# Will this change to a Trainium2 kernel pass its check?

The kernel runs 3 model parts in a row (unet, rnnt, qwen05) on the 8 cores of one Trainium2 chip. It is written with Tile and Bass and kept as a source tree under src/, which a build step joins into one file. The check builds it, runs it in the instruction-level simulator with the race detector on, and compares the outputs with a reference. The source before the change passes.

## The change

~~~diff
--- a/src/common/exchange.py
+++ b/src/common/exchange.py
@@ -1,12 +1,14 @@
+from src.common.order import behind
 from src.common.shapes import CORES
 ALL = [list(range(CORES))]
-def gather(k, dst, src, pattern, stream="main", **sizes):
-    _send(k, dst, src, stream, sizes, repeat=pattern)
+def gather(k, dst, src, pattern, stream="main", after=None, **sizes):
+    _send(k, dst, src, stream, sizes, after, repeat=pattern)
 def scatter(k, dst, src, pattern, stream="main", **sizes):
-    _send(k, dst, src, stream, sizes, rearrange=pattern)
-def _send(k, dst, src, stream, sizes, **word):
+    _send(k, dst, src, stream, sizes, None, rearrange=pattern)
+def _send(k, dst, src, stream, sizes, after, **word):
     with k.tc.collective(replica_groups=ALL, shared_outs=[dst], sems=1, stream=stream) as cc:
         (recv,) = cc.sems
         inc = cc.remote_dma_broadcast_einops(dst, src, remote_sem=recv, sizes=sizes or None, **word)
+        behind(k, cc.last_trigger.ins, after)
         cc.wait_inc(recv, inc, acquire=[dst])
 
--- a/src/common/output.py
+++ b/src/common/output.py
@@ -1,5 +1,4 @@
 from src.common.exchange import gather
-from src.common.order import queued
 from src.common.shapes import BF16, CORES, P, RUN
 class Rows:
     def __init__(self, k, n, part, own, ch):
@@ -11,12 +10,11 @@
         for t in range(tiles):
             k.nc.tensor.transpose(ps[:, t, :], y[:, t, :], k.consts.ident[:])
         k.nc.vector.tensor_copy(self.rows[:], ps[:].rearrange("p t c -> p (t c)"))
-    def send(self):
+    def send(self, after=None):
         self.every = self.k.nc.dram_tensor(self.name, [self.own // RUN, CORES, RUN, self.ch], BF16)
-        gather(self.k, self.every[:, :, :, :], self.rows[:], "R (i s) c -> S i R s c", stream="rows", s=RUN)
-    def store(self, engine, after=None):
+        gather(self.k, self.every[:, :, :, :], self.rows[:], "R (i s) c -> S i R s c", stream="rows", after=after, s=RUN)
+    def store(self, engine):
         first = self.own * CORES * int(self.part or 0)
         out = self.k.outs[self.n][first : first + self.own * CORES, :].rearrange("(i r s) c -> i r s c", r=CORES, s=RUN)
-        dma = engine.dma_start(out=out, in_=self.every[:, :, :, :])
-        queued(self.k, dma.ins, after)
+        engine.dma_start(out=out, in_=self.every[:, :, :, :])
 
--- a/src/qwen/attention.py
+++ b/src/qwen/attention.py
@@ -18,14 +18,14 @@
         self.mix, self.p, self.tot, self.pt = k.sb(f"q_mix{h}", [P, PER, OWN], BF16), {}, {}, {}
     def scores(self, i, g):
         k, nc, h, part = self.k, self.k.nc, self.h, slice(g * D, g * D + D)
-        w, ps = h * EACH + i, k.ps("qs_ps", [ROWS, WINDOWS, CORES, RUN], bank=4 + g)
+        w, ps = h * EACH + i, k.ps("qs_ps", [ROWS, WINDOWS, CORES, RUN], bank=4 - 2 * i + g)
         heads = self.q[part, i].rearrange("p m s -> p (m s)")
         for b in range(h + 1):
             n = EACH if b < h else i + 1
             nc.tensor.matmul(ps[:, b * EACH : b * EACH + n], lhsT=heads, rhs=self.keys[b][part, :n], start=b == 0, stop=False, skip_group_check=True)
         nc.tensor.matmul(ps[:, w], lhsT=self.spread, rhs=self.mask, start=False, stop=True, skip_group_check=True)
-        self.p[i, g] = k.sb(f"qp{g}", [ROWS, WINDOWS * P], BF16)
-        self.tot[i, g] = exponents(k, "qw", ps[:, : w + 1].rearrange("q i r s -> q (i r s)"), self.p[i, g][:, : (w + 1) * P], g)
+        self.p[i, g] = k.sb(f"qp{h}{i}{g}", [ROWS, WINDOWS * P], BF16)
+        self.tot[i, g] = exponents(k, "qw", ps[:, : w + 1].rearrange("q i r s -> q (i r s)"), self.p[i, g][:, : (w + 1) * P], f"{i}{g}")
     def turned(self, i, g):
         k = self.k
         k.nc.vector.reciprocal(out=self.tot[i, g][:], in_=self.tot[i, g][:])
@@ -46,11 +46,14 @@
         for i in range(EACH):
             for g in range(GROUPS):
                 self.scores(i, g)
-            yield
+        yield
+        for i in range(EACH):
             for g in range(GROUPS):
                 self.turned(i, g)
+            if i:
+                self.mixed(i - 1)
             yield
-            self.mixed(i)
+        self.mixed(EACH - 1)
         yield
 def add_attention(k, l, h, x, mix, name):
     nc, out = k.nc, k.sb(name, [P, TILES, OWN], F32)
--- a/src/qwen/feed.py
+++ b/src/qwen/feed.py
@@ -3,11 +3,11 @@
 from src.common.norm import over_rows, over_tiles
 from src.common.shapes import ACT, ALU, BF16, CORES, F32, P
 from src.qwen.config import OWN, TILES, TOKENS, UNIT_TILES
-from src.qwen.project import row_factor
+from src.qwen.project import row_factor, squares_summed
 def spread_rows(k, l, h, x, vec):
     nc, xg, out = k.nc, k.sb(f"q_xg{h}", [P, TILES, OWN], F32), k.sb(f"q_h{h}", [P, TILES, OWN], BF16)
     nc.gpsimd.tensor_tensor(out=xg[:], in0=x[:], in1=over_rows(vec["g_m", l], OWN), op=ALU.mult)
-    factor = row_factor(k, h, x, bank=5)
+    factor = row_factor(k, h, squares_summed(k, h, x, bank=5))
     nc.vector.tensor_tensor(out=out[:], in0=xg[:], in1=over_tiles(factor[:], TILES), op=ALU.mult)
     every = k.sb(f"h_all{h}", [P, CORES, TILES * OWN], BF16)
     gather(k, every[:], out[:].rearrange("p t n -> p (t n)"), "R p f -> S p R f", stream=f"rows_of_{h}")
@@ -26,7 +26,7 @@
         nc.vector.tensor_tensor(out=hid[:size, m, :], in0=gate[:size], in1=flat[:, 1], op=ALU.mult)
         if m == 0:
             k.stream.window(f"units{l}{h}", mm)
-        yield
+        yield mm
 def shares(k, l, h, hid):
     nc, w = k.nc, k.stream[f"qwen_down{l}"]
     part = k.sb(f"part{h}", [P, CORES, TILES * OWN], BF16)
--- a/src/qwen/layer.py
+++ b/src/qwen/layer.py
@@ -7,7 +7,7 @@
 from src.qwen.rows import first_rows, result
 class Qwen:
     def __init__(self, k, pid):
-        self.k, self.x, self.queries, self.every, self.sent, self.parts = k, [None] * HALVES, {}, {}, {}, {}
+        self.k, self.x, self.queries, self.every, self.sent, self.parts, self.first = k, [None] * HALVES, {}, {}, {}, {}, {}
         self.tables = load.Tables(k, pid)
         self.keys, self.values = ([[None] * HALVES for _ in range(LAYERS)] for _ in range(2))
     def prepare(self):
@@ -16,7 +16,9 @@
     def begin(self, h, y1):
         self.x[h] = first_rows(self.k, h, y1)
     def project(self, l, h):
-        self.queries[h], self.every[h] = project_half(self.k, l, h, self.x[h], self.vec, self.tables)
+        if l:
+            self.settle(h)
+        self.queries[h], self.every[h] = yield from project_half(self.k, l, h, self.x[h], self.vec, self.tables)
     def attend(self, l, h):
         k, q, every = self.k, self.queries[h], self.every[h]
         self.keys[l][h], self.values[l][h], first = every, *value_tiles(k, h, every)
@@ -27,9 +29,14 @@
         yield
         self.sent[h] = spread_rows(k, l, h, self.x[h], self.vec)
         yield
+    def side(self, l, h):
+        yield from self.project(l, h)
+        yield from self.attend(l, h)
     def feed(self, l, h):
         hid = self.k.sb(f"hid{h}", [P, len(UNIT_TILES), TOKENS], BF16)
-        yield from units(self.k, l, h, self.sent[h], hid)
+        for mm in units(self.k, l, h, self.sent[h], hid):
+            self.first.setdefault(f"units{l}{h}", mm)
+            yield
         self.parts[h] = yield from shares(self.k, l, h, hid)
     def settle(self, h):
         self.x[h] = add_shares(self.k, h, self.x[h], self.parts[h], f"q_xa{h}")
--- a/src/qwen/plan.py
+++ b/src/qwen/plan.py
@@ -6,11 +6,13 @@
     ITEMS += [(f"{name}{h}", size) for name, size in (
         ("q_xa", 896), ("q_xb", 896), ("q_xg", 896), ("q_sq", 448), ("q_v", 128), ("q_y", 128), ("q_t", 128), ("q_h", 448),
         ("kv_t", 256), ("kv_b", 128), ("k_cos", 128), ("k_sin", 128), ("kv_send", 128), ("kv_all", 1024), ("v_keys", 512),
-        ("q_q", 448), ("q_mix", 448), ("q_pair", 256), ("h_all", 3584), ("hid", 2560), ("qp", 1024), ("qpt", 896), ("qw_max", 32), ("qw_sum", 32), ("gate", 1024), ("rows1", 1280))]
+        ("q_q", 448), ("q_mix", 448), ("q_pair", 256), ("h_all", 3584), ("hid", 2560), ("qp", 1024), ("qpt", 896), ("qw_max0", 32), ("qw_sum0", 32), ("qw_max1", 32), ("qw_sum1", 32), ("gate", 1024), ("rows1", 1280))]
 ITEMS += [("q_f", 896), ("q_b", 448), ("q_cos", 896), ("q_sin", 896)]
 PLAN = lay(*SHARED, [(f"{name}{h}", 3584) for h in range(2) for name in ("part", "parts")]) | lay(*REST, ITEMS)
 for h in range(2):
     PLAN[f"q_out{h}"] = PLAN[f"q_h{h}"]
     PLAN[f"rows2{h}"] = PLAN[f"h_all{h}"]
     PLAN[f"v_flat{h}"] = PLAN[f"q_xg{h}"]
+    for g in range(2):
+        PLAN[f"qp{h}0{g}"], PLAN[f"qp{h}1{g}"] = PLAN[f"qp{g}"], PLAN[f"hid{h}"] + 1024 * g
 
--- a/src/qwen/project.py
+++ b/src/qwen/project.py
@@ -3,13 +3,14 @@
 from src.common.norm import column_sums, over_rows, over_tiles, rsqrt
 from src.common.shapes import ACT, ALU, BF16, CORES, D, F32, P
 from src.qwen.config import CH, EACH, EPS, OWN, PER, RUN, TILES
-def row_factor(k, h, x, bank):
-    nc, sq = k.nc, k.sb(f"q_sq{h}", [P, TILES, OWN], BF16)
-    nc.scalar.activation(out=sq[:], in_=x[:], func=ACT.Square)
-    tot = column_sums(k, "rms_ps", sq, bank)
+def squares_summed(k, h, x, bank):
+    sq = k.sb(f"q_sq{h}", [P, TILES, OWN], BF16)
+    k.nc.scalar.activation(out=sq[:], in_=x[:], func=ACT.Square)
+    return column_sums(k, "rms_ps", sq, bank)
+def row_factor(k, h, tot):
     v, y, t = (k.sb(f"{n}{h}", [P, OWN], F32) for n in ("q_v", "q_y", "q_t"))
-    nc.vector.tensor_scalar(out=v[:], in0=tot[:], scalar1=1.0 / CH, scalar2=EPS, op0=ALU.mult, op1=ALU.add)
-    rsqrt(nc, y[:], v[:], t[:])
+    k.nc.vector.tensor_scalar(out=v[:], in0=tot[:], scalar1=1.0 / CH, scalar2=EPS, op0=ALU.mult, op1=ALU.add)
+    rsqrt(k.nc, y[:], v[:], t[:])
     return y
 def rotate(k, names, x, trig, rot, ps, out, like):
     nc, n = k.nc, x.shape[1]
@@ -18,15 +19,12 @@
     nc.gpsimd.tensor_tensor(out=a[:], in0=x, in1=over_tiles(trig[:, 0], n), op=ALU.mult)
     nc.vector.tensor_tensor(out=b[:], in0=ps, in1=over_tiles(trig[:, 1], n), op=ALU.mult)
     nc.vector.tensor_tensor(out=out, in0=like(a[:]), in1=like(b[:]), op=ALU.add)
-def keys_values(k, l, h, xg, factor, vec, trig, rot):
+def keys_values(k, l, h, ps, factor, vec, trig, rot):
     nc = k.nc
-    ps = k.ps("kv_ps", [P, 2, OWN], bank=5)
-    for n, name in enumerate("kv"):
-        project(nc, ps[:, n, :], k.stream[f"qwen_{name}{l}"], 0, xg)
     t, b, send = k.sb(f"kv_t{h}", [P, 2, OWN], F32), k.sb(f"kv_b{h}", [P, 1, OWN], BF16), k.sb(f"kv_send{h}", [P, 2, OWN], BF16)
     nc.vector.tensor_tensor(out=t[:], in0=ps[:], in1=over_tiles(factor[:], 2), op=ALU.mult)
     nc.vector.tensor_scalar(out=b[:, 0, :], in0=t[:, 0, :], scalar1=vec["b_k", l], scalar2=None, op0=ALU.add)
-    nc.vector.tensor_scalar(out=send[:, 1, :], in0=t[:, 1, :], scalar1=vec["b_v", l], scalar2=None, op0=ALU.add)
+    nc.scalar.activation(out=send[:, 1, :], in_=t[:, 1, :], func=ACT.Identity, bias=vec["b_v", l], scale=1.0)
     rot_ps = k.ps("krot_ps", [P, 1, OWN], bank=6)
     rotate(k, (f"k_cos{h}", f"k_sin{h}"), b[:], trig[:, 0:2], rot, rot_ps[:], send[:, 0:1, :], lambda v: v)
     every = k.sb(f"kv_all{h}", [P, CORES, 2 * OWN], BF16)
@@ -38,12 +36,9 @@
         n = tiles.stop - tiles.start
         k.nc.vector.tensor_tensor(out=f[out, odd : 7 : 2, :], in0=ps[src, tiles, :], in1=over_tiles(factor[src, :], n), op=ALU.mult)
     return f
-def queries(k, l, h, xg, factor, vec, trig, rot):
-    nc, ps = k.nc, k.ps("q_ps", [P, TILES, OWN], bank=7)
-    for m in range(TILES):
-        project(nc, ps[:, m, :], k.stream[f"qwen_q{l}"], m, xg)
+def queries(k, l, h, ps, factor, vec, trig, rot):
     f, b, q = pair_heads(k, ps, factor), k.sb("q_b", [P, PER, OWN], BF16), k.sb(f"q_q{h}", [P, EACH, PER, RUN], BF16)
-    nc.vector.tensor_tensor(out=b[:], in0=f[:], in1=over_rows(vec["b_q", l], OWN), op=ALU.add)
+    k.nc.vector.tensor_tensor(out=b[:], in0=f[:], in1=over_rows(vec["b_q", l], OWN), op=ALU.add)
     rot_ps = k.ps("qrot_ps", [P, PER, OWN], bank=6)
     rotate(k, ("q_cos", "q_sin"), b[:], trig[:, 2:4], rot, rot_ps[:], q[:].rearrange("p i m s -> p m i s"),
            lambda v: v.rearrange("p m (i s) -> p m i s", i=EACH))
@@ -51,8 +46,18 @@
 def project_half(k, l, h, x, vec, tables):
     xg = k.sb(f"q_xg{h}", [P, TILES, OWN], BF16)
     k.nc.vector.tensor_tensor(out=xg[:], in0=x[:], in1=over_rows(vec["g_a", l], OWN), op=ALU.mult)
-    factor = row_factor(k, h, x, bank=7)
+    kv_ps, q_ps = k.ps("kv_ps", [P, 2, OWN], bank=5), k.ps("q_ps", [P, TILES, OWN], bank=7)
+    for n, name in enumerate("kv"):
+        project(k.nc, kv_ps[:, n, :], k.stream[f"qwen_{name}{l}"], 0, xg)
+    tot = squares_summed(k, h, x, bank=4)
+    for m in range(TILES):
+        project(k.nc, q_ps[:, m, :], k.stream[f"qwen_q{l}"], m, xg)
+    factor = row_factor(k, h, tot)
+    yield
     trig = tables.trig[:, :, h * OWN : (h + 1) * OWN]
-    every = keys_values(k, l, h, xg, factor, vec, trig, tables.rot)
-    return queries(k, l, h, xg, factor, vec, trig, tables.rot), every
+    every = keys_values(k, l, h, kv_ps, factor, vec, trig, tables.rot)
+    yield
+    q = queries(k, l, h, q_ps, factor, vec, trig, tables.rot)
+    yield
+    return q, every
 
--- a/src/schedule.py
+++ b/src/schedule.py
@@ -10,6 +10,7 @@
 from src.unet.load import loads as unet_loads
 from src.windows import WINDOWS
 A, B = 0, 1
+WOVEN = "sm sm sm smm sm sm sm sm s"
 def run(k):
     pid = k.nc.partition_id()
     k.stream = Stream(k, unet_loads(k.ins) + rnnt_loads(k.ins) + qwen_loads(k.ins), WINDOWS)
@@ -28,29 +29,22 @@
         rows0.send()
         through(rnnt.finish(A))
         qwen.begin(A, rnnt.y1[A])
-        qwen.project(0, A)
+        through(qwen.project(0, A))
         rnnt.steps(2, 4)
         weave(qwen.attend(0, A), rnnt.finish(B), "ms ms ms ms mmm")
         qwen.begin(B, rnnt.y1[B])
-        qwen.project(0, B)
         rows0.store(k.nc.sync)
-        weave(qwen.feed(0, A), qwen.attend(0, B), "mmm s m s m s m s m s")
+        weave(qwen.feed(0, A), qwen.side(0, B), WOVEN)
         for rows in rnnt.rows:
-            rows.send()
-        qwen.settle(A)
-        qwen.project(1, A)
-        weave(qwen.feed(0, B), qwen.attend(1, A), "mm s m s m s m s m s m s")
+            rows.send(after=qwen.first["units00"])
+        weave(qwen.feed(0, B), qwen.side(1, A), WOVEN)
         for rows in rnnt.rows:
             rows.store(k.nc.sync)
-        qwen.settle(B)
-        qwen.project(1, B)
-        weave(qwen.feed(1, A), qwen.attend(1, B), "mmm s m s m s m s m s")
+        weave(qwen.feed(1, A), qwen.side(1, B), WOVEN)
         qwen.settle(A)
         ends = [qwen.result(A)]
-        chain = qwen.feed(1, B)
-        next(chain)
-        ends[0].send()
-        through(chain)
+        through(qwen.feed(1, B))
+        ends[0].send(after=qwen.first["units11"])
         ends[0].store(k.nc.sync)
         qwen.settle(B)
         ends.append(qwen.result(B))
~~~

## Review

The change moves score tiles to new PSUM banks and new SBUF offsets, weaves projections with the feed and delays sends. Which files make up src, so that the deciding code can be found?

~~~text
$ wc -l src/*
    1 src/NAME
  206 src/build.py
   23 src/common/arena.py
    8 src/common/batch.py
   18 src/common/consts.py
   11 src/common/exchange.py
   52 src/common/groupnorm.py
   11 src/common/kernel.py
    6 src/common/matmul.py
   19 src/common/norm.py
   17 src/common/order.py
   21 src/common/output.py
   28 src/common/section.py
   13 src/common/shapes.py
   14 src/common/softmax.py
   40 src/common/stream.py
   24 src/common/vectors.py
   13 src/common/warm.py
   10 src/common/weave.py
   18 src/main.py
   61 src/qwen/attention.py
   12 src/qwen/config.py
   52 src/qwen/feed.py
   37 src/qwen/layer.py
   59 src/qwen/load.py
   15 src/qwen/plan.py
   57 src/qwen/project.py
   14 src/qwen/rows.py
    9 src/rnnt/config.py
   26 src/rnnt/layer.py
   17 src/rnnt/load.py
   51 src/rnnt/mlp.py
    8 src/rnnt/plan.py
   79 src/rnnt/steps.py
   58 src/schedule.py
   45 src/unet/attention.py
    8 src/unet/config.py
   33 src/unet/layer.py
   25 src/unet/load.py
   12 src/unet/output.py
   11 src/unet/plan.py
   44 src/unet/qkv.py
   68 src/unet/resnet.py
   10 src/windows.py
 1364 total
~~~

The listing named the small helper files in src/common. How does arena.py place memory?

~~~text
$ grep -rnE . src/common/arena.py
1:from src.common.shapes import F32, P, nbytes
2:RING = 0, 154368
3:KEEP = 154368, 158528
4:ACTS = 158528, 212480
5:BANK = 2048
6:def lay(start, end, items):
7:    out, at = {}, start
8:    for name, size in items:
9:        out[name], at = at, at + (size + 31) // 32 * 32
10:    assert at <= end, f"plan needs {at - end} bytes more"
11:    return out
12:class Arena:
13:    def __init__(self, sbuf, psum, plan):
14:        self.sbuf, self.psum, self.plan = sbuf, psum, plan
15:    def sb(self, name, shape, dtype=F32, at=None):
16:        at = self.plan[name] if at is None else at
17:        return self.sbuf.tile(list(shape), dtype, name=name, tag=name, offset=at)
18:    def ps(self, name, shape, bank, dtype=F32):
19:        cols = 1
20:        for n in shape[1:]:
21:            cols *= n
22:        assert shape[0] <= P and bank * BANK + cols * nbytes(dtype) <= 8 * BANK, name
23:        return self.psum.tile(list(shape), dtype, name=name, tag=f"{name}{bank}", offset=bank * BANK)
~~~

The listing gave src/common/order.py 17 lines. What do the helpers behind and queued do with an instruction, and what happens when after is None?

~~~text
$ cat -n src/common/order.py | sed -n '1,17p'
1	from contextlib import contextmanager
2	from concourse import mybir
3	SYNC = mybir.DependencyInfo(mybir.DependencyClass.Sync, mybir.DependencyReason.DATA)
4	QUEUE = mybir.DependencyInfo(mybir.DependencyClass.NoSync, mybir.DependencyReason.SCHED_ONLY)
5	def behind(k, ins, other):
6	    if other is not None:
7	        k.tc.add_manual_dep(ins, other.ins.name, SYNC, reason="held back")
8	def queued(k, ins, other):
9	    if other is not None and not k.by_hand:
10	        k.tc.add_manual_dep(ins, other.ins.name, QUEUE, reason="queued")
11	@contextmanager
12	def by_hand(k):
13	    e = mybir.EngineType
14	    with k.tc.manual_schedule(engines={e.PE, e.Activation, e.DVE, e.SP}):
15	        k.by_hand = True
16	        yield
17	        k.by_hand = False
~~~

The listing gave src/qwen/attention.py 61 lines. Which banks and tiles do scores, turned and mixed use, and in what order are they read and written?

~~~text
$ cat -n src/qwen/attention.py | sed -n '1,61p'
1	from src.common.matmul import accumulate, project
2	from src.common.shapes import ALU, BF16, CORES, D, F32, P
3	from src.common.softmax import divided, exponents, turn
4	from src.qwen.config import EACH, GROUPS, OWN, PER, ROWS, RUN, TILES, WINDOWS
5	def value_tiles(k, h, every):
6	    nc, ps = k.nc, k.ps("vt_ps", [P, EACH, P], bank=6, dtype=BF16)
7	    flat, out = k.sb(f"v_flat{h}", [P, EACH, CORES, RUN], BF16), k.sb(f"v_keys{h}", [P, EACH, P], BF16)
8	    first = nc.gpsimd.tensor_copy(flat[:], every[:, :, 1, :].rearrange("p r (i s) -> p i r s", i=EACH))
9	    for i in range(EACH):
10	        nc.tensor.transpose(ps[:, i, :], flat[:, i].rearrange("p r s -> p (r s)"), k.consts.ident[:])
11	    nc.vector.tensor_copy(out[:], ps[:])
12	    return out, first
13	class Attention:
14	    def __init__(self, k, h, q, keys, values, tables):
15	        self.k, self.h, self.q, self.values = k, h, q, values
16	        self.keys = [every[:, :, 0, :].rearrange("p r (i s) -> p i r s", s=RUN) for every in keys]
17	        self.spread, self.mask = tables.spread[:].rearrange("s m t -> s (m t)"), tables.mask[:].rearrange("s (r t) -> s r t", r=CORES)
18	        self.mix, self.p, self.tot, self.pt = k.sb(f"q_mix{h}", [P, PER, OWN], BF16), {}, {}, {}
19	    def scores(self, i, g):
20	        k, nc, h, part = self.k, self.k.nc, self.h, slice(g * D, g * D + D)
21	        w, ps = h * EACH + i, k.ps("qs_ps", [ROWS, WINDOWS, CORES, RUN], bank=4 + g)
22	        heads = self.q[part, i].rearrange("p m s -> p (m s)")
23	        for b in range(h + 1):
24	            n = EACH if b < h else i + 1
25	            nc.tensor.matmul(ps[:, b * EACH : b * EACH + n], lhsT=heads, rhs=self.keys[b][part, :n], start=b == 0, stop=False, skip_group_check=True)
26	        nc.tensor.matmul(ps[:, w], lhsT=self.spread, rhs=self.mask, start=False, stop=True, skip_group_check=True)
27	        self.p[i, g] = k.sb(f"qp{g}", [ROWS, WINDOWS * P], BF16)
28	        self.tot[i, g] = exponents(k, "qw", ps[:, : w + 1].rearrange("q i r s -> q (i r s)"), self.p[i, g][:, : (w + 1) * P], g)
29	    def turned(self, i, g):
30	        k = self.k
31	        k.nc.vector.reciprocal(out=self.tot[i, g][:], in_=self.tot[i, g][:])
32	        self.pt[i, g] = k.sb(f"qpt{g}", [P, WINDOWS, ROWS], BF16)
33	        turn(k, self.p.pop((i, g)), self.h * EACH + i + 1, k.ps("qpt_ps", [P, WINDOWS, ROWS], bank=6, dtype=BF16), self.pt[i, g],
34	             k.nc.vector.tensor_copy if g else k.nc.scalar.copy)
35	    def mixed(self, i):
36	        k, w = self.k, self.h * EACH + i
37	        ps, pair = k.ps("qmix_ps", [ROWS, GROUPS, D], bank=7), k.sb(f"q_pair{self.h}", [ROWS, GROUPS, D], BF16)
38	        for g in range(GROUPS):
39	            accumulate(k.nc, ps[:, g, :], ((self.pt[i, g][:, j, :], self.values[j // EACH][:, j % EACH, g * D : g * D + D]) for j in range(w + 1)))
40	        for g in range(GROUPS):
41	            divided(k, pair[:, g, :], ps[:, g, :], self.tot[i, g][:])
42	        back = k.ps("qback_ps", [P, ROWS], bank=7, dtype=BF16)
43	        k.nc.tensor.transpose(back[:], pair[:].rearrange("q g d -> q (g d)"), k.consts.ident[:ROWS, :ROWS])
44	        self.last = k.nc.scalar.copy(self.mix[:, :, i * RUN : (i + 1) * RUN], back[:].rearrange("p (m s) -> p m s", m=PER))
45	    def run(self):
46	        for i in range(EACH):
47	            for g in range(GROUPS):
48	                self.scores(i, g)
49	            yield
50	            for g in range(GROUPS):
51	                self.turned(i, g)
52	            yield
53	            self.mixed(i)
54	        yield
55	def add_attention(k, l, h, x, mix, name):
56	    nc, out = k.nc, k.sb(name, [P, TILES, OWN], F32)
57	    ps = k.ps("qo_ps", [P, TILES, OWN], bank=4)
58	    for m in range(TILES):
59	        project(nc, ps[:, m, :], k.stream[f"qwen_o{l}"], m, mix)
60	    nc.vector.tensor_tensor(out=out[:], in0=ps[:], in1=x[:], op=ALU.add)
61	    return out
~~~

The arena places an SBUF tile at its planned (or given) offset with its name as tag, and a PSUM tile at its bank with name and bank as tag; order.py adds manual dependencies, and its by_hand region lists PE, Activation, DVE and SP for the written order. The changed run() would call turned(1) before mixed(0), while line 32 gives both i values the same tile name qpt{g}. The hazards are qpt reuse, qp over hid, the moved score banks, and held-back sends. What sizes and sharing does src/qwen/plan.py give to qpt, qp, hid and the score sums before the change?

~~~text
$ cat -n src/qwen/plan.py | sed -n '1,15p'
1	from src.common.arena import ACTS, lay
2	SHARED = ACTS[0], ACTS[0] + 14976
3	REST = SHARED[1], ACTS[1]
4	ITEMS = []
5	for h in range(2):
6	    ITEMS += [(f"{name}{h}", size) for name, size in (
7	        ("q_xa", 896), ("q_xb", 896), ("q_xg", 896), ("q_sq", 448), ("q_v", 128), ("q_y", 128), ("q_t", 128), ("q_h", 448),
8	        ("kv_t", 256), ("kv_b", 128), ("k_cos", 128), ("k_sin", 128), ("kv_send", 128), ("kv_all", 1024), ("v_keys", 512),
9	        ("q_q", 448), ("q_mix", 448), ("q_pair", 256), ("h_all", 3584), ("hid", 2560), ("qp", 1024), ("qpt", 896), ("qw_max", 32), ("qw_sum", 32), ("gate", 1024), ("rows1", 1280))]
10	ITEMS += [("q_f", 896), ("q_b", 448), ("q_cos", 896), ("q_sin", 896)]
11	PLAN = lay(*SHARED, [(f"{name}{h}", 3584) for h in range(2) for name in ("part", "parts")]) | lay(*REST, ITEMS)
12	for h in range(2):
13	    PLAN[f"q_out{h}"] = PLAN[f"q_h{h}"]
14	    PLAN[f"rows2{h}"] = PLAN[f"h_all{h}"]
15	    PLAN[f"v_flat{h}"] = PLAN[f"q_xg{h}"]
~~~

The plan gives qpt0 and qpt1 896 bytes each, with one place per g and no place per i. How do turn, exponents and divided in src/common/softmax.py name their tiles and which engines read and write the scores?

~~~text
$ cat -n src/common/softmax.py | sed -n '1,14p'
1	from src.common.shapes import ACT, ALU, AX, F32
2	def exponents(k, name, scores, p, slot):
3	    nc, rows = k.nc, scores.shape[0]
4	    low, tot = (k.sb(f"{name}_{n}{slot}", [rows, 1], F32) for n in ("max", "sum"))
5	    nc.vector.tensor_reduce(out=low[:], in_=scores, axis=AX.X, op=ALU.max, negate=True)
6	    nc.scalar.activation(out=p, in_=scores, func=ACT.Exp, bias=low[:], scale=1.0, accum_out=tot[:])
7	    return tot
8	def turn(k, p, blocks, ps, out, copy):
9	    rows = p.shape[0]
10	    for b in range(blocks):
11	        k.nc.tensor.transpose(ps[:, b, :], p[:, b * 128 : b * 128 + 128], k.consts.ident[:rows, :rows])
12	    copy(out[:, :blocks, :], ps[:, :blocks, :])
13	def divided(k, out, mixed, tot):
14	    k.nc.vector.tensor_scalar(out=out, in0=mixed, scalar1=tot, scalar2=None, op0=ALU.mult)
~~~

softmax.py shows turn writing the qpt tile by copy at line 12. Which Tile pages in docs explain pool.tile with offset and the order of allocation and last use?

~~~text
$ grep -rnE 'pool\.tile\(.*offset|`offset=|offset=N|bytes of (an|the) (older|earlier)|manual_schedule' docs
(library or docs, not printed)
~~~

The search pointed to docs/trainium-docs/programming-models/02-tile.md lines 29 to 65 for offset tiles and 184 for hand order; Tile adds waits for tiles that share bytes. What exactly does an overwriting tile wait for?

~~~text
$ cat -n docs/trainium-docs/programming-models/02-tile.md | sed -n '24,84p'
(library or docs, not printed)
~~~

What does the manual_schedule region promise about engines that are listed, and what happens if the written order asks an instruction to wait for one written later on the same engine?

~~~text
$ cat -n docs/trainium-docs/programming-models/02-tile.md | sed -n '180,222p'
(library or docs, not printed)
~~~

The page says a placed tile's first write waits for the last use of tiles written earlier on its bytes, and that under manual_schedule the compile ends in a deadlock if an instruction on an ordered engine needs a pool slot whose release hangs solely on a later one of that engine. The change also touches feed.py, where the feed's PSUM banks are placed. Which banks do units, shares and spread_rows use, and where do they yield?

~~~text
$ cat -n src/qwen/feed.py | sed -n '1,52p'
1	from src.common.exchange import gather, scatter
2	from src.common.matmul import accumulate
3	from src.common.norm import over_rows, over_tiles
4	from src.common.shapes import ACT, ALU, BF16, CORES, F32, P
5	from src.qwen.config import OWN, TILES, TOKENS, UNIT_TILES
6	from src.qwen.project import row_factor
7	def spread_rows(k, l, h, x, vec):
8	    nc, xg, out = k.nc, k.sb(f"q_xg{h}", [P, TILES, OWN], F32), k.sb(f"q_h{h}", [P, TILES, OWN], BF16)
9	    nc.gpsimd.tensor_tensor(out=xg[:], in0=x[:], in1=over_rows(vec["g_m", l], OWN), op=ALU.mult)
10	    factor = row_factor(k, h, x, bank=5)
11	    nc.vector.tensor_tensor(out=out[:], in0=xg[:], in1=over_tiles(factor[:], TILES), op=ALU.mult)
12	    every = k.sb(f"h_all{h}", [P, CORES, TILES * OWN], BF16)
13	    gather(k, every[:], out[:].rearrange("p t n -> p (t n)"), "R p f -> S p R f", stream=f"rows_of_{h}")
14	    return every
15	def units(k, l, h, every, hid):
16	    nc, rows = k.nc, every[:].rearrange("p r (t n) -> p t r n", t=TILES)
17	    for m, size in enumerate(UNIT_TILES):
18	        ps = k.ps("unit_ps", [P, 2, CORES, OWN], bank=m % 2)
19	        for n, name in enumerate(("gate", "up")):
20	            w = k.stream[f"qwen_{name}{l}"]
21	            mm = accumulate(nc, ps[:size, n], ((w[:, t, m * P : m * P + size], rows[:, t]) for t in range(TILES)))
22	        gate = k.sb(f"gate{m % 2}", [P, TOKENS], F32)
23	        flat = ps[:size].rearrange("p n r t -> p n (r t)")
24	        nc.scalar.activation(out=gate[:size], in_=flat[:, 0], func=ACT.Tanh, scale=0.5)
25	        nc.vector.scalar_tensor_tensor(out=gate[:size], in0=gate[:size], scalar=1.0, in1=flat[:, 0], op0=ALU.add, op1=ALU.mult)
26	        nc.vector.tensor_tensor(out=hid[:size, m, :], in0=gate[:size], in1=flat[:, 1], op=ALU.mult)
27	        if m == 0:
28	            k.stream.window(f"units{l}{h}", mm)
29	        yield
30	def shares(k, l, h, hid):
31	    nc, w = k.nc, k.stream[f"qwen_down{l}"]
32	    part = k.sb(f"part{h}", [P, CORES, TILES * OWN], BF16)
33	    by_tile = part[:].rearrange("p r (t n) -> p t r n", t=TILES)
34	    for a in range(0, TILES, 2):
35	        b = min(a + 2, TILES)
36	        ps = k.ps("wd_ps", [P, 2, CORES, OWN], bank=2 + a // 2 % 2)
37	        for m in range(a, b):
38	            accumulate(nc, ps[:, m - a], ((w[:size, t, m * P : (m + 1) * P], hid[:size, t].rearrange("p (r n) -> p r n", r=CORES))
39	                                          for t, size in enumerate(UNIT_TILES)))
40	        (nc.scalar.copy if a // 2 % 2 else nc.vector.tensor_copy)(by_tile[:, a:b], ps[:, : b - a])
41	        if b < TILES:
42	            yield
43	    parts = k.sb(f"parts{h}", [P, CORES, TILES * OWN], BF16)
44	    scatter(k, parts[:], part[:], "R p S f -> S p R f", stream=f"parts{h}")
45	    yield
46	    return parts
47	def add_shares(k, h, x, parts, name):
48	    nc, tot = k.nc, k.ps("tot_ps", [P, TILES * OWN], bank=6)
49	    accumulate(nc, tot[:], ((k.consts.half[:], parts[:, r, :]) for r in range(CORES)))
50	    out = k.sb(name, [P, TILES, OWN], F32)
51	    nc.vector.tensor_tensor(out=out[:], in0=tot[:].rearrange("p (t n) -> p t n", t=TILES), in1=x[:], op=ALU.add)
52	    return out
~~~

feed.py puts units on banks 0 and 1, shares on 2 and 3, and add_shares on 6. What are UNIT_TILES, TILES, OWN and TOKENS in src/qwen/config.py, so that the nine steps of WOVEN can be compared with the yields of feed and side?

~~~text
$ cat -n src/qwen/config.py | sed -n '1,12p'
1	CH, TILES, LAYERS = 896, 7, 2
2	GROUPS, PER = 2, 7
3	RUN, WINDOWS, HALVES = 16, 4, 2
4	EACH = WINDOWS // HALVES
5	OWN = EACH * RUN
6	TOKENS = OWN * 8
7	ROWS = PER * RUN
8	UNITS = 608
9	UNIT_TILES = (128, 128, 128, 128, 96)
10	EPS = 1e-6
11	SCALE = 0.125
12	NEVER = -1e30
~~~

config.py gives five unit tiles and seven channel tiles, so feed yields 5 + 4 = 9 times and side 3 + 4 + 2 = 9 times, as many as WOVEN's nine m and nine s. Its lines 2 to 7 give EACH 2, so turned(1) and turned(0) place their qpt tiles of one g on the same bytes. For the qpt cycle, on which engine do accumulate's reads in mixed run?

~~~text
$ cat -n src/common/matmul.py | sed -n '1,6p'
1	def accumulate(nc, out, pairs, last=False):
2	    pairs = list(pairs)
3	    all_of_them = [nc.tensor.matmul(out, lhsT=lhsT, rhs=rhs, start=n == 0, stop=n == len(pairs) - 1) for n, (lhsT, rhs) in enumerate(pairs)]
4	    return all_of_them[-1 if last else 0]
5	def project(nc, out, w, m, act, size=128):
6	    return accumulate(nc, out, ((w[:, t, m * 128 : m * 128 + size], act[:, t]) for t in range(w.shape[1])))
~~~

matmul.py line 3 puts accumulate on nc.tensor. Does the check on the changed kernel stop on the qpt wait chain?

## Verdict

1. The changed Attention.run calls turned(0), turned(1), mixed(0), mixed(1). The old run called mixed(i) before turned(i + 1).
2. attention.py line 32 still places pt[i, g] at qpt{g}, and plan.py line 9 gives one place per g. The new plan separates qp and the qw sums by i, but not qpt.
3. Tile makes the first write of a placed tile wait for the last use of the earlier tile there. The scalar copy of turned(1) for g=0 (softmax.py line 12) therefore waits for mixed(0)'s matmul reading pt[0, 0] (attention.py line 39, matmul.py line 3).
4. turned(1) for g=1 transposes on nc.tensor into qpt_ps, bank 6, the bank of g=0. It waits for that scalar copy, qpt_ps's last reader.
5. order.py line 14 keeps PE in written order: those transposes precede mixed(0)'s matmuls. So PE waits for Activation, which waits for a later PE instruction: a cycle.
6. Other hazards: WOVEN has nine m and nine s, equal to 5 + 4 and 3 + 4 + 2 yields. Score banks 2 and 3 meet wd_ps, whose copy (feed.py line 40) is written before each yield. The qp tiles on hid, the held-back sends and the remaining bank reuse were not followed to the end and stay open, with less weight.
7. The first attend meets the cycle, so the build likely stops with a deadlock.

Forecast: deadlock.

## The check

~~~text
tile_stack_unet_rnnt_qwen05.py: 42 modules, 1212 lines
E   concourse.bass_interp.DeadlockException: Deadlock detected!
E   Tile rms_ps_1802 (needed by I-1803, InstMatmult from src/common/norm.py:14) is waiting for a slot of tag 'rms_ps4' of pool 'banks' (bufs=1); live tiles on the bytes of that tag's free slots: gates1_1195.
E   If tiles on the same bytes must be live at the same time, give one of them other bytes, for example with offset= or a larger ring window.
Core 0 deadlocked waiting for tile slot rms_ps_1802 (space=PSUM, bytes=262144, tag=Some("rms_ps4_banks_98")) in I-1803
(cores stuck: [0]; every core's waits and its program are in check.log)
1 failed
~~~

## Finding the cause

The check answered with a deadlock, but at rms_ps4, which waits for gates1 to leave bank 4, not at qpt. When is the gates tile in src/rnnt/steps.py last used in steps(0, 2) and steps(2, 4)?

~~~text
$ cat -n src/rnnt/steps.py | sed -n '1,79p'
1	from src.common.section import Section
2	from src.common.shapes import ACT, ALU, BF16, F32, P
3	from src.common.warm import warm
4	from src.rnnt.config import BATCHES, OWN, RUN, SLOTS, TILES, WARM
5	BANK = 512
6	def first_state(k, hc_rows):
7	    nc = k.nc
8	    ps = k.ps("hc_ps", [P, TILES, 2 * RUN], bank=6, dtype=BF16)
9	    for t in range(TILES):
10	        nc.tensor.transpose(ps[:, t, :], hc_rows[:, t * P : (t + 1) * P], k.consts.ident[: 2 * RUN, : 2 * RUN])
11	    h, c = k.sb("h_init", [P, TILES, RUN], BF16), k.sb("cell", [P, TILES, RUN], F32)
12	    nc.vector.tensor_scalar(out=h[:], in0=ps[:, :, :RUN], scalar1=2.0, scalar2=None, op0=ALU.mult)
13	    nc.vector.tensor_scalar(out=c[:], in0=ps[:, :, RUN:], scalar1=2.0, scalar2=None, op0=ALU.mult)
14	    return h, c
15	def block(k, name, t, slot, u):
16	    at = (SLOTS[slot] * TILES + u) * P
17	    return k.stream["rnnt_" + name][:, t, at : at + P]
18	def biases(k, b_in):
19	    batches, rows = [], 4 * TILES
20	    for n, us in enumerate(BATCHES):
21	        ps = k.ps(f"gates{n}", [P, len(us), BANK], bank=us[0])
22	        for j, u in enumerate(us):
23	            for pair in (0, 2):
24	                first, second = (SLOTS[pair + i] * TILES + u for i in (0, 1))
25	                pick = k.consts.twice[:rows, min(first, second) : max(first, second) + 1 : TILES]
26	                pick = (pick if first < second else pick[:, ::-1]).unsqueeze(2).to_broadcast([rows, 2, OWN])
27	                out = ps[:, j, pair * OWN : (pair + 2) * OWN].rearrange("p (g n) -> p g n", g=2)
28	                k.nc.tensor.matmul(out, lhsT=b_in[:], rhs=pick, start=pair == 0, stop=False, skip_group_check=True)
29	        batches.append(ps)
30	    return batches
31	def drive(k, batches, x):
32	    x2 = k.sb("x_twice", [P, TILES, OWN], BF16)
33	    k.nc.vector.tensor_scalar(out=x2[:], in0=x[:, :, :OWN], scalar1=2.0, scalar2=None, op0=ALU.mult)
34	    warm(k, WARM, None)
35	    for ps, us in zip(batches, BATCHES):
36	        for j, u in enumerate(us):
37	            for slot in range(4):
38	                for t in range(TILES):
39	                    k.nc.tensor.matmul(ps[:, j, slot * OWN : (slot + 1) * OWN], lhsT=block(k, "in", t, slot, u), rhs=x2[:, t, :],
40	                                       start=False, stop=False, skip_group_check=True)
41	class Recurrence:
42	    def __init__(self, k, batches, state, cell, trail):
43	        self.k, self.batches, self.first, self.state, self.cell, self.trail = k, batches, state, state, cell, trail
44	        self.weights = k.stream["rnnt_back"]
45	        self.scratch = [[k.sb(f"{name}{n}", shape, F32) for name, shape in (
46	            ("sig", [P, len(us), 3, RUN]), ("tan", [P, len(us), RUN]), ("prod", [P, len(us), RUN]), ("tcell", [P, len(us), RUN]))]
47	            for n, us in enumerate(BATCHES)]
48	    def add(self, n, i, tiles, last):
49	        for j, u in enumerate(BATCHES[n]):
50	            for slot in range(4):
51	                at = slot * OWN + i * RUN
52	                for t in tiles:
53	                    mm = self.k.nc.tensor.matmul(self.batches[n][:, j, at : at + RUN], lhsT=block(self.k, "back", t, slot, u), rhs=self.state[:, t, :],
54	                                                 start=False, stop=last and t == tiles[-1], skip_group_check=True)
55	        return mm
56	    def update(self, s, n, i, gates_ready):
57	        nc, us, cols = self.k.nc, BATCHES[n], slice(i * RUN, (i + 1) * RUN)
58	        u, (sig, tan, old, tc), cell = slice(us[0], us[-1] + 1), self.scratch[n], self.cell
59	        gates = self.batches[n][:, :, : 4 * OWN].rearrange("p u (g n) -> p u g n", g=4)
60	        stt = nc.vector.scalar_tensor_tensor
61	        a = s.run("act", lambda: nc.scalar.activation(out=sig[:], in_=gates[:, :, 0:3, cols], func=ACT.Tanh, scale=0.25), [gates_ready])
62	        b = s.run("act", lambda: nc.scalar.activation(out=tan[:], in_=gates[:, :, 3, cols], func=ACT.Tanh, scale=0.5))
63	        c = s.run("dve", lambda: stt(out=old[:], in0=sig[:, :, 1], scalar=1.0, in1=cell[:, u], op0=ALU.add, op1=ALU.mult), [a])
64	        d = s.run("dve", lambda: stt(out=tan[:], in0=sig[:, :, 0], scalar=1.0, in1=tan[:], op0=ALU.add, op1=ALU.mult), [b])
65	        e = s.run("dve", lambda: stt(out=cell[:, u], in0=old[:], scalar=0.5, in1=tan[:], op0=ALU.mult, op1=ALU.add), [c, d])
66	        f = s.run("act", lambda: nc.scalar.activation(out=tc[:], in_=cell[:, u], func=ACT.Tanh, scale=0.5), [e])
67	        return s.run("dve", lambda: stt(out=self.trail[:, u, cols], in0=sig[:, :, 2], scalar=1.0, in1=tc[:], op0=ALU.add, op1=ALU.mult), [f])
68	    def steps(self, first, last):
69	        early, late = list(BATCHES[0]), list(BATCHES[1])
70	        tiles = [self.weights, *([] if first else [self.first]), self.cell, self.trail, *self.batches, *sum(self.scratch, [])]
71	        with Section(self.k, f"steps{first}", tiles, lane=0) as s:
72	            done = ()
73	            for i in range(first, last):
74	                s.run("pe", lambda: self.add(0, i, early, False), done[:1], mark=False)
75	                ready = s.run("pe", lambda: self.add(0, i, late, True), done[1:])
76	                one = self.update(s, 0, i, ready)
77	                ready = s.run("pe", lambda: self.add(1, i, early + late, True), done)
78	                done = one, self.update(s, 1, i, ready)
79	                self.state = self.trail[:, :, i * RUN : (i + 1) * RUN]
~~~

The message names gates1_1195 and rms_ps_1802 at norm.py line 14. What does check.log print about the wait and about qpt?

~~~text
$ grep -rnE 'rms_ps|gates1|qpt|is waiting|Deadlock' check.log
14420:Core 0 deadlocked waiting for tile slot rms_ps_1802 (space=PSUM, bytes=262144, tag=Some("rms_ps4_banks_98")) in instruction I-1803
14728:I-1398:  PE Matmult no_sync_deps=[I-1383] out=[sym_ap(gates1_1195)] in=[sym_ap(h_init_457), sym_ap(w_rnnt_back_994)] start_tensor_calc=False stop_tensor_calc=False tile_size=(128, 128) tile_position=(0, 0)  layer=timed_kernel
14729:I-1399:  PE Matmult no_sync_deps=[I-1398] out=[sym_ap(gates1_1195)] in=[sym_ap(h_init_457), sym_ap(w_rnnt_back_994)] start_tensor_calc=False stop_tensor_calc=False tile_size=(128, 128) tile_position=(0, 0)  layer=timed_kernel
14730:I-1400:  PE Matmult no_sync_deps=[I-1399] out=[sym_ap(gates1_1195)] in=[sym_ap(h_init_457), sym_ap(w_rnnt_back_994)] start_tensor_calc=False stop_tensor_calc=False tile_size=(128, 128) tile_position=(0, 0)  layer=timed_kernel
14731:I-1401:  PE Matmult no_sync_deps=[I-1400] out=[sym_ap(gates1_1195)] in=[sym_ap(h_init_457), sym_ap(w_rnnt_back_994)] start_tensor_calc=False stop_tensor_calc=False tile_size=(128, 128) tile_position=(0, 0)  layer=timed_kernel
14732:I-1402:  PE Matmult no_sync_deps=[I-1401] out=[sym_ap(gates1_1195)] in=[sym_ap(h_init_457), sym_ap(w_rnnt_back_994)] start_tensor_calc=False stop_tensor_calc=True tile_size=(128, 128) tile_position=(0, 0)  layer=timed_kernel
14733:I-1403:  PE Matmult no_sync_deps=[I-1402] out=[sym_ap(gates1_1195)] in=[sym_ap(h_init_457), sym_ap(w_rnnt_back_994)] start_tensor_calc=False stop_tensor_calc=False tile_size=(128, 128) tile_position=(0, 0)  layer=timed_kernel
14734:I-1404:  PE Matmult no_sync_deps=[I-1403] out=[sym_ap(gates1_1195)] in=[sym_ap(h_init_457), sym_ap(w_rnnt_back_994)] start_tensor_calc=False stop_tensor_calc=False tile_size=(128, 128) tile_position=(0, 0)  layer=timed_kernel
14735:I-1405:  PE Matmult no_sync_deps=[I-1404] out=[sym_ap(gates1_1195)] in=[sym_ap(h_init_457), sym_ap(w_rnnt_back_994)] start_tensor_calc=False stop_tensor_calc=False tile_size=(128, 128) tile_position=(0, 0)  layer=timed_kernel
14736:I-1406:  PE Matmult no_sync_deps=[I-1405] out=[sym_ap(gates1_1195)] in=[sym_ap(h_init_457), sym_ap(w_rnnt_back_994)] start_tensor_calc=False stop_tensor_calc=False tile_size=(128, 128) tile_position=(0, 0)  layer=timed_kernel
14737:I-1407:  PE Matmult no_sync_deps=[I-1406] out=[sym_ap(gates1_1195)] in=[sym_ap(h_init_457), sym_ap(w_rnnt_back_994)] start_tensor_calc=False stop_tensor_calc=True tile_size=(128, 128) tile_position=(0, 0)  layer=timed_kernel
14738:I-1408:  PE Matmult no_sync_deps=[I-1407] out=[sym_ap(gates1_1195)] in=[sym_ap(h_init_457), sym_ap(w_rnnt_back_994)] start_tensor_calc=False stop_tensor_calc=False tile_size=(128, 128) tile_position=(0, 0)  layer=timed_kernel
14739:I-1409:  PE Matmult no_sync_deps=[I-1408] out=[sym_ap(gates1_1195)] in=[sym_ap(h_init_457), sym_ap(w_rnnt_back_994)] start_tensor_calc=False stop_tensor_calc=False tile_size=(128, 128) tile_position=(0, 0)  layer=timed_kernel
[cut]
~~~

The diff is now in src/. How do the changed projection lines in src/qwen/project.py order the squares, their bank and the factor around the first yield?

~~~text
$ cat -n src/qwen/project.py | sed -n '1,64p'
1	from src.common.exchange import gather
2	from src.common.matmul import project
3	from src.common.norm import column_sums, over_rows, over_tiles, rsqrt
4	from src.common.shapes import ACT, ALU, BF16, CORES, D, F32, P
5	from src.qwen.config import CH, EACH, EPS, OWN, PER, RUN, TILES
6	def squares_summed(k, h, x, bank):
7	    sq = k.sb(f"q_sq{h}", [P, TILES, OWN], BF16)
8	    k.nc.scalar.activation(out=sq[:], in_=x[:], func=ACT.Square)
9	    return column_sums(k, "rms_ps", sq, bank)
10	def row_factor(k, h, tot):
11	    v, y, t = (k.sb(f"{n}{h}", [P, OWN], F32) for n in ("q_v", "q_y", "q_t"))
12	    k.nc.vector.tensor_scalar(out=v[:], in0=tot[:], scalar1=1.0 / CH, scalar2=EPS, op0=ALU.mult, op1=ALU.add)
13	    rsqrt(k.nc, y[:], v[:], t[:])
14	    return y
15	def rotate(k, names, x, trig, rot, ps, out, like):
16	    nc, n = k.nc, x.shape[1]
17	    a, b = (k.sb(name, [P, n, OWN], F32) for name in names)
18	    nc.tensor.matmul(ps, lhsT=rot, rhs=x, start=True, stop=True)
19	    nc.gpsimd.tensor_tensor(out=a[:], in0=x, in1=over_tiles(trig[:, 0], n), op=ALU.mult)
20	    nc.vector.tensor_tensor(out=b[:], in0=ps, in1=over_tiles(trig[:, 1], n), op=ALU.mult)
21	    nc.vector.tensor_tensor(out=out, in0=like(a[:]), in1=like(b[:]), op=ALU.add)
22	def keys_values(k, l, h, ps, factor, vec, trig, rot):
23	    nc = k.nc
24	    t, b, send = k.sb(f"kv_t{h}", [P, 2, OWN], F32), k.sb(f"kv_b{h}", [P, 1, OWN], BF16), k.sb(f"kv_send{h}", [P, 2, OWN], BF16)
25	    nc.vector.tensor_tensor(out=t[:], in0=ps[:], in1=over_tiles(factor[:], 2), op=ALU.mult)
26	    nc.vector.tensor_scalar(out=b[:, 0, :], in0=t[:, 0, :], scalar1=vec["b_k", l], scalar2=None, op0=ALU.add)
27	    nc.scalar.activation(out=send[:, 1, :], in_=t[:, 1, :], func=ACT.Identity, bias=vec["b_v", l], scale=1.0)
28	    rot_ps = k.ps("krot_ps", [P, 1, OWN], bank=6)
29	    rotate(k, (f"k_cos{h}", f"k_sin{h}"), b[:], trig[:, 0:2], rot, rot_ps[:], send[:, 0:1, :], lambda v: v)
30	    every = k.sb(f"kv_all{h}", [P, CORES, 2 * OWN], BF16)
31	    gather(k, every[:], send[:].rearrange("p n t -> p (n t)"), "R p f -> S p R f", stream=f"kv{h}")
32	    return every[:].rearrange("p r (n t) -> p r n t", n=2)
33	def pair_heads(k, ps, factor):
34	    f, lo, hi = k.sb("q_f", [P, PER, OWN], F32), slice(0, D), slice(D, P)
35	    for out, odd, src, tiles in ((lo, 0, lo, slice(0, 4)), (lo, 1, hi, slice(0, 3)), (hi, 0, hi, slice(3, 7)), (hi, 1, lo, slice(4, 7))):
36	        n = tiles.stop - tiles.start
37	        k.nc.vector.tensor_tensor(out=f[out, odd : 7 : 2, :], in0=ps[src, tiles, :], in1=over_tiles(factor[src, :], n), op=ALU.mult)
38	    return f
39	def queries(k, l, h, ps, factor, vec, trig, rot):
40	    f, b, q = pair_heads(k, ps, factor), k.sb("q_b", [P, PER, OWN], BF16), k.sb(f"q_q{h}", [P, EACH, PER, RUN], BF16)
41	    k.nc.vector.tensor_tensor(out=b[:], in0=f[:], in1=over_rows(vec["b_q", l], OWN), op=ALU.add)
42	    rot_ps = k.ps("qrot_ps", [P, PER, OWN], bank=6)
43	    rotate(k, ("q_cos", "q_sin"), b[:], trig[:, 2:4], rot, rot_ps[:], q[:].rearrange("p i m s -> p m i s"),
44	           lambda v: v.rearrange("p m (i s) -> p m i s", i=EACH))
45	    return q
46	def project_half(k, l, h, x, vec, tables):
47	    xg = k.sb(f"q_xg{h}", [P, TILES, OWN], BF16)
48	    k.nc.vector.tensor_tensor(out=xg[:], in0=x[:], in1=over_rows(vec["g_a", l], OWN), op=ALU.mult)
49	    kv_ps, q_ps = k.ps("kv_ps", [P, 2, OWN], bank=5), k.ps("q_ps", [P, TILES, OWN], bank=7)
50	    for n, name in enumerate("kv"):
51	        project(k.nc, kv_ps[:, n, :], k.stream[f"qwen_{name}{l}"], 0, xg)
52	    tot = squares_summed(k, h, x, bank=4)
53	    for m in range(TILES):
54	        project(k.nc, q_ps[:, m, :], k.stream[f"qwen_q{l}"], m, xg)
55	    factor = row_factor(k, h, tot)
56	    yield
57	    trig = tables.trig[:, :, h * OWN : (h + 1) * OWN]
58	    every = keys_values(k, l, h, kv_ps, factor, vec, trig, tables.rot)
59	    yield
60	    q = queries(k, l, h, q_ps, factor, vec, trig, tables.rot)
61	    yield
62	    return q, every
~~~

The qpt cycle was not the one printed, so it remains a second suspect. Do the changed lines of src/qwen/attention.py still place every pt of one g on one place, and turn i before mixing i - 1?

~~~text
$ cat -n src/qwen/attention.py | sed -n '19,64p'
19	    def scores(self, i, g):
20	        k, nc, h, part = self.k, self.k.nc, self.h, slice(g * D, g * D + D)
21	        w, ps = h * EACH + i, k.ps("qs_ps", [ROWS, WINDOWS, CORES, RUN], bank=4 - 2 * i + g)
22	        heads = self.q[part, i].rearrange("p m s -> p (m s)")
23	        for b in range(h + 1):
24	            n = EACH if b < h else i + 1
25	            nc.tensor.matmul(ps[:, b * EACH : b * EACH + n], lhsT=heads, rhs=self.keys[b][part, :n], start=b == 0, stop=False, skip_group_check=True)
26	        nc.tensor.matmul(ps[:, w], lhsT=self.spread, rhs=self.mask, start=False, stop=True, skip_group_check=True)
27	        self.p[i, g] = k.sb(f"qp{h}{i}{g}", [ROWS, WINDOWS * P], BF16)
28	        self.tot[i, g] = exponents(k, "qw", ps[:, : w + 1].rearrange("q i r s -> q (i r s)"), self.p[i, g][:, : (w + 1) * P], f"{i}{g}")
29	    def turned(self, i, g):
30	        k = self.k
31	        k.nc.vector.reciprocal(out=self.tot[i, g][:], in_=self.tot[i, g][:])
32	        self.pt[i, g] = k.sb(f"qpt{g}", [P, WINDOWS, ROWS], BF16)
33	        turn(k, self.p.pop((i, g)), self.h * EACH + i + 1, k.ps("qpt_ps", [P, WINDOWS, ROWS], bank=6, dtype=BF16), self.pt[i, g],
34	             k.nc.vector.tensor_copy if g else k.nc.scalar.copy)
35	    def mixed(self, i):
36	        k, w = self.k, self.h * EACH + i
37	        ps, pair = k.ps("qmix_ps", [ROWS, GROUPS, D], bank=7), k.sb(f"q_pair{self.h}", [ROWS, GROUPS, D], BF16)
38	        for g in range(GROUPS):
39	            accumulate(k.nc, ps[:, g, :], ((self.pt[i, g][:, j, :], self.values[j // EACH][:, j % EACH, g * D : g * D + D]) for j in range(w + 1)))
40	        for g in range(GROUPS):
41	            divided(k, pair[:, g, :], ps[:, g, :], self.tot[i, g][:])
42	        back = k.ps("qback_ps", [P, ROWS], bank=7, dtype=BF16)
43	        k.nc.tensor.transpose(back[:], pair[:].rearrange("q g d -> q (g d)"), k.consts.ident[:ROWS, :ROWS])
44	        self.last = k.nc.scalar.copy(self.mix[:, :, i * RUN : (i + 1) * RUN], back[:].rearrange("p (m s) -> p m s", m=PER))
45	    def run(self):
46	        for i in range(EACH):
47	            for g in range(GROUPS):
48	                self.scores(i, g)
49	        yield
50	        for i in range(EACH):
51	            for g in range(GROUPS):
52	                self.turned(i, g)
53	            if i:
54	                self.mixed(i - 1)
55	            yield
56	        self.mixed(EACH - 1)
57	        yield
58	def add_attention(k, l, h, x, mix, name):
59	    nc, out = k.nc, k.sb(name, [P, TILES, OWN], F32)
60	    ps = k.ps("qo_ps", [P, TILES, OWN], bank=4)
61	    for m in range(TILES):
62	        project(nc, ps[:, m, :], k.stream[f"qwen_o{l}"], m, mix)
63	    nc.vector.tensor_tensor(out=out[:], in0=ps[:], in1=x[:], op=ALU.add)
64	    return out
~~~

steps.py keeps the gates tiles alive through steps(2, 4), and project_half now asks bank 4 in between; attention.py still has one qpt place per g. Which banks does BATCHES in src/rnnt/config.py give to gates1?

~~~text
$ cat -n src/rnnt/config.py | sed -n '1,9p'
1	CH, TILES, STEPS, RUN = 640, 5, 4, 16
2	OWN = STEPS * RUN
3	HALF = OWN // 2
4	HID = 1280
5	EPS = 1e-5
6	SLOTS = (0, 1, 3, 2)
7	BATCHES = ((0, 1, 2), (3, 4))
8	VECTORS = ("b_o", "g_m", "b_m", "b_mup", "b_mdown")
9	WARM = 10
~~~

The message names tag rms_ps4 (bank 4) and gates1 as live on its bytes, and the changed attend also interleaves with rnnt.finish(B). Which banks does mlp.py hold across its yields, so that bank 6 could serve the sums and attend could not block finish?

~~~text
$ cat -n src/rnnt/mlp.py | sed -n '1,51p'
1	from src.common.matmul import project
2	from src.common.norm import column_sums, over_rows, over_tiles, rsqrt
3	from src.common.output import Rows
4	from src.common.shapes import ACT, ALU, BF16, F32, P
5	from src.rnnt.config import CH, EPS, HALF, HID, TILES
6	def add_states(k, h, x, trail, vec):
7	    nc, out, rows = k.nc, k.sb(f"r_x{h}", [P, TILES, HALF], F32), slice(h * HALF, (h + 1) * HALF)
8	    ps = k.ps("ro_ps", [P, TILES, HALF], bank=5)
9	    for m in range(TILES):
10	        project(nc, ps[:, m, :], k.stream["rnnt_o"], m, trail[:, :, rows])
11	    nc.gpsimd.tensor_tensor(out=out[:], in0=x[:, :, rows], in1=over_rows(vec["b_o"], HALF), op=ALU.add)
12	    nc.vector.scalar_tensor_tensor(out=out[:], in0=ps[:], scalar=0.5, in1=out[:], op0=ALU.mult, op1=ALU.add)
13	    return out
14	def layer_norm(k, x, vec):
15	    nc = k.nc
16	    xb, c = k.sb("r_xb", [P, TILES, HALF], BF16), k.sb("r_c", [P, TILES, HALF], F32)
17	    nc.vector.tensor_copy(xb[:], x[:])
18	    tot = column_sums(k, "ln_ps", xb, bank=6)
19	    nc.vector.scalar_tensor_tensor(out=c[:], in0=over_tiles(tot[:], TILES), scalar=-1.0 / CH, in1=x[:], op0=ALU.mult, op1=ALU.add)
20	    yield
21	    sq = k.sb("r_sq", [P, TILES, HALF], BF16)
22	    nc.scalar.activation(out=sq[:], in_=c[:], func=ACT.Square)
23	    var = column_sums(k, "ln_ps", sq, bank=6)
24	    v, y, t = (k.sb(n, [P, HALF], F32) for n in ("r_v", "r_y", "r_t"))
25	    nc.vector.tensor_scalar(out=v[:], in0=var[:], scalar1=1.0 / CH, scalar2=EPS, op0=ALU.mult, op1=ALU.add)
26	    nc.gpsimd.tensor_tensor(out=c[:], in0=c[:], in1=over_rows(vec["g_m"], HALF), op=ALU.mult)
27	    rsqrt(nc, y[:], v[:], t[:])
28	    yield
29	    nc.vector.tensor_tensor(out=c[:], in0=c[:], in1=over_tiles(y[:], TILES), op=ALU.mult)
30	    h = k.sb("r_h", [P, TILES, HALF], BF16)
31	    nc.vector.tensor_tensor(out=h[:], in0=c[:], in1=over_rows(vec["b_m"], HALF), op=ALU.add)
32	    return h
33	def mlp(k, n, x, h, vec):
34	    nc, hid, half = k.nc, k.sb("r_hid", [P, HID // P, HALF], BF16), HID // P // 2
35	    for a in range(2):
36	        ps = k.ps("up_ps", [P, half, HALF], bank=5 + a)
37	        for m in range(half):
38	            project(nc, ps[:, m, :], k.stream["rnnt_mup"], a * half + m, h)
39	        part, bias = hid[:, a * half : (a + 1) * half, :], vec["b_mup"][:, a * half : (a + 1) * half]
40	        nc.vector.tensor_tensor(out=part, in0=ps[:], in1=over_rows(bias, HALF), op=ALU.add)
41	        nc.vector.tensor_scalar(out=part, in0=part, scalar1=0.0, scalar2=None, op0=ALU.max)
42	    yield
43	    nc.gpsimd.tensor_tensor(out=x[:], in0=x[:], in1=over_rows(vec["b_mdown"], HALF), op=ALU.add)
44	    ps = k.ps("down_ps", [P, TILES, HALF], bank=7)
45	    for m in range(TILES):
46	        project(nc, ps[:, m, :], k.stream["rnnt_mdown"], m, hid)
47	    y1 = k.sb(f"r_out{n}", [P, TILES, HALF], BF16)
48	    nc.vector.tensor_tensor(out=y1[:], in0=ps[:], in1=x[:], op=ALU.add)
49	    rows = Rows(k, 1, n, HALF, CH)
50	    rows.turn(y1)
51	    return y1, rows
~~~

For the second suspect, qpt needs bytes for i = 1. Who uses the q_cos, q_sin, q_f and q_b places in src, and are they used beyond queries, so that a pt tile could lie there during attention?

~~~text
$ grep -rnE 'q_cos|q_sin|q_f"|q_b"' src
src/qwen/project.py:34:    f, lo, hi = k.sb("q_f", [P, PER, OWN], F32), slice(0, D), slice(D, P)
src/qwen/project.py:40:    f, b, q = pair_heads(k, ps, factor), k.sb("q_b", [P, PER, OWN], BF16), k.sb(f"q_q{h}", [P, EACH, PER, RUN], BF16)
src/qwen/project.py:43:    rotate(k, ("q_cos", "q_sin"), b[:], trig[:, 2:4], rot, rot_ps[:], q[:].rearrange("p i m s -> p m i s"),
src/qwen/plan.py:10:ITEMS += [("q_f", 896), ("q_b", 448), ("q_cos", 896), ("q_sin", 896)]
~~~

Which lines of the changed plan.py give qp its places, so that a place for qpt with i can be added beside them?

~~~text
$ cat -n src/qwen/plan.py | sed -n '1,18p'
1	from src.common.arena import ACTS, lay
2	SHARED = ACTS[0], ACTS[0] + 14976
3	REST = SHARED[1], ACTS[1]
4	ITEMS = []
5	for h in range(2):
6	    ITEMS += [(f"{name}{h}", size) for name, size in (
7	        ("q_xa", 896), ("q_xb", 896), ("q_xg", 896), ("q_sq", 448), ("q_v", 128), ("q_y", 128), ("q_t", 128), ("q_h", 448),
8	        ("kv_t", 256), ("kv_b", 128), ("k_cos", 128), ("k_sin", 128), ("kv_send", 128), ("kv_all", 1024), ("v_keys", 512),
9	        ("q_q", 448), ("q_mix", 448), ("q_pair", 256), ("h_all", 3584), ("hid", 2560), ("qp", 1024), ("qpt", 896), ("qw_max0", 32), ("qw_sum0", 32), ("qw_max1", 32), ("qw_sum1", 32), ("gate", 1024), ("rows1", 1280))]
10	ITEMS += [("q_f", 896), ("q_b", 448), ("q_cos", 896), ("q_sin", 896)]
11	PLAN = lay(*SHARED, [(f"{name}{h}", 3584) for h in range(2) for name in ("part", "parts")]) | lay(*REST, ITEMS)
12	for h in range(2):
13	    PLAN[f"q_out{h}"] = PLAN[f"q_h{h}"]
14	    PLAN[f"rows2{h}"] = PLAN[f"h_all{h}"]
15	    PLAN[f"v_flat{h}"] = PLAN[f"q_xg{h}"]
16	    for g in range(2):
17	        PLAN[f"qp{h}0{g}"], PLAN[f"qp{h}1{g}"] = PLAN[f"qp{g}"], PLAN[f"hid{h}"] + 1024 * g
~~~

plan.py line 17 gives qp places by i but none for qpt, q_cos and q_sin appear in project.py's rotate for queries and in plan.py line 10, and mlp.py holds no tile of banks 5, 6 or 7 across a yield. Do the sums on bank 6 and a second place for qpt end both blocks?

The message names rms_ps on bank 4, waiting for gates1. BATCHES (rnnt/config.py line 7) puts gates1 on banks 3 and 4, and steps(2, 4) still uses it. schedule.py runs project(0, A) before steps(2, 4), and by_hand keeps PE in written order: the sums' matmul waits for a tile that later PE matmuls must use. The change moved the sums from bank 7 to bank 4 (project.py line 52). Bank 6 is free there: row_factor reads the sums before krot_ps. A second cycle likely follows: turned(1) writes qpt{g} before mixed(0) has read it, while PE's transposes of (1, 1) wait through qpt_ps for that copy, ahead of mixed(0). q_cos and q_sin, 896 bytes each, serve queries, written before attention, so they can hold qpt for i = 1.

~~~diff
--- a/src/qwen/attention.py
+++ b/src/qwen/attention.py
@@ -29,7 +29,7 @@
     def turned(self, i, g):
         k = self.k
         k.nc.vector.reciprocal(out=self.tot[i, g][:], in_=self.tot[i, g][:])
-        self.pt[i, g] = k.sb(f"qpt{g}", [P, WINDOWS, ROWS], BF16)
+        self.pt[i, g] = k.sb(f"qpt{i}{g}", [P, WINDOWS, ROWS], BF16)
         turn(k, self.p.pop((i, g)), self.h * EACH + i + 1, k.ps("qpt_ps", [P, WINDOWS, ROWS], bank=6, dtype=BF16), self.pt[i, g],
              k.nc.vector.tensor_copy if g else k.nc.scalar.copy)
     def mixed(self, i):
--- a/src/qwen/plan.py
+++ b/src/qwen/plan.py
@@ -15,4 +15,5 @@
     PLAN[f"v_flat{h}"] = PLAN[f"q_xg{h}"]
     for g in range(2):
         PLAN[f"qp{h}0{g}"], PLAN[f"qp{h}1{g}"] = PLAN[f"qp{g}"], PLAN[f"hid{h}"] + 1024 * g
+        PLAN[f"qpt0{g}"], PLAN[f"qpt1{g}"] = PLAN[f"qpt{g}"], PLAN[("q_cos", "q_sin")[g]]
 
--- a/src/qwen/project.py
+++ b/src/qwen/project.py
@@ -49,7 +49,7 @@
     kv_ps, q_ps = k.ps("kv_ps", [P, 2, OWN], bank=5), k.ps("q_ps", [P, TILES, OWN], bank=7)
     for n, name in enumerate("kv"):
         project(k.nc, kv_ps[:, n, :], k.stream[f"qwen_{name}{l}"], 0, xg)
-    tot = squares_summed(k, h, x, bank=4)
+    tot = squares_summed(k, h, x, bank=6)
     for m in range(TILES):
         project(k.nc, q_ps[:, m, :], k.stream[f"qwen_q{l}"], m, xg)
     factor = row_factor(k, h, tot)
~~~

The build likely gets past rms_ps and past the transposes of the second window, and the check likely passes with the reference's values. The open risk is another tile wait in the woven halves or in the held-back sends, which were not followed to the end.

~~~text
tile_stack_unet_rnnt_qwen05.py: 42 modules, 1213 lines
Relative error of output 0 in the simulator: 2.865e-03
Relative error of output 1 in the simulator: 3.731e-03
Relative error of output 2 in the simulator: 4.201e-03
1 passed
~~~

The fix was run again with one part left out at a time (lines of the changed kernel):
- src/qwen/attention.py:32: needed; without it: E   concourse.bass_interp.DeadlockException: Deadlock detected!
- src/qwen/plan.py:18: needed; without it: E   KeyError: 'qpt00'
- src/qwen/project.py:52: needed; without it: E   concourse.bass_interp.DeadlockException: Deadlock detected!

## Why

The build stops at rms_ps: the changed project_half placed the sums on bank 4, while gates1 (banks 3 and 4) still had PE work in steps(2, 4), written after project(0, A); the message names both tiles. A second chain lies in Attention.run: turned(1) comes before mixed(0), and attention.py line 32 gave both windows one qpt place per g. The passing run moved the sums to bank 6 and gave qpt a place per window; with project.py line 52 or attention.py line 32 left out, the check reported a deadlock. In these runs, a tile placed on bytes of an earlier tile that later-written PE work still used, with PE held behind that wait, failed; other bytes held.

Read before the verdict: src/common/order.py:1-17, src/qwen/attention.py:1-61, src/qwen/plan.py:1-15, src/common/softmax.py:1-14, docs/trainium-docs/programming-models/02-tile.md:24-84, docs/trainium-docs/programming-models/02-tile.md:180-222, src/qwen/feed.py:1-52, src/qwen/config.py:1-12, src/common/matmul.py:1-6.
